# Will this change to a Trainium2 kernel pass its check?

The kernel runs 3 model parts in a row (bertl, olmo1, exaone) on the 8 cores of one Trainium2 chip. It is written with Tile and Bass and kept as a source tree under src/, which a build step joins into one file. The check builds it, runs it in the instruction-level simulator with the race detector on, and compares the outputs with a reference. The source before the change passes.

## The change

~~~diff
--- a/src/bertl/attention.py
+++ b/src/bertl/attention.py
@@ -1,6 +1,6 @@
 from src.bertl import plan
 from src.bertl.config import BV
-from src.common.banks import half_words, hold, keep_warm, turn, work
+from src.common.banks import hold, keep_warm, turn, work
 from src.common.kit import ACT, ALU, X
 UNITS = 12
 AHEAD = 3
@@ -20,7 +20,7 @@
             j, h = head_rows(i)
             t = i % 3
             k.pe.wait_ge(k.free[b], r)
-            keep_warm(k, b, (0, 3, 3, 4)[i] if i < 4 else 2)
+            keep_warm(k, b, (0, 3, 3, 4)[i] if i < 4 else 1)
             k.pe.matmul(k.bank[b][:, :384], k.t["q"][h, j, t * 128 : t * 128 + 128], k.t["k"][h, j, :], start=True, stop=True).then_inc(k.ready[b])
         u = i - AHEAD
         if 0 <= u < UNITS:
@@ -28,7 +28,7 @@
             k.pe.wait_ge(k.sem("b_scaled"), u + 1)
             k.pe.wait_ge(k.free[b], r)
             for a in range(3):
-                last = k.pe.transpose(half_words(k, b)[:, a * 128 : a * 128 + 128], k.t["p"][:, u % 4, a * 128 : a * 128 + 128], k.tab["ident"])
+                last = k.pe.matmul(k.bank[b][:, a * 128 : a * 128 + 128], k.t["p"][:, u % 4, a * 128 : a * 128 + 128], k.tab["ident"], start=True, stop=True)
             last.then_inc(k.ready[b])
         if u >= 3 and u % 3 == 0:
             mix_head(k, u // 3 - 1)
@@ -42,19 +42,18 @@
     for a in range(3):
         mm = k.pe.matmul(k.bank[b][h, :384], k.t["v"][:, a, hh * 64 : hh * 64 + 64], k.t["pt"][:, hh % 2, a, :], start=a == 0, stop=a == 2)
     mm.then_inc(k.ready[b] if hh % 2 else k.sem("b_mixed"))
-def copy_turned(k, engine, u):
+def copy_turned(k, u):
     b, r = turn(plan.T_ATT + u)
     hh, t = u // 3, u % 3
-    engine.wait_ge(k.ready[b], r + 1)
+    k.act.wait_ge(k.ready[b], r + 1)
     if hh >= 2:
         bm, rm = hold(plan.L_MIX)
-        engine.wait_ge(*((k.ready[bm], rm + 1) if hh % 2 else (k.sem("b_mixed"), 1)))
-    dst, src = k.t["pt"][:, hh % 2, :, t * 128 : t * 128 + 128], half_words(k, b)[:, :384].rearrange("p (a c) -> p a c", a=3)
-    copy = k.dve.tensor_copy(dst, src) if engine is k.dve else k.act.copy(dst, src)
-    copy.then_inc(k.free[b])
+        k.act.wait_ge(*((k.ready[bm], rm + 1) if hh % 2 else (k.sem("b_mixed"), 1)))
+    dst, src = k.t["pt"][:, hh % 2, :, t * 128 : t * 128 + 128], k.bank[b][:, :384].rearrange("p (a c) -> p a c", a=3)
+    k.act.copy(dst, src).then_inc(k.free[b])
 def dve(k):
     stat = k.t["stat"]
-    for i in range(UNITS + 4):
+    for i in range(UNITS + 1):
         if i < UNITS:
             b, r = work(plan.W_ATT + i)
             k.dve.wait_ge(k.ready[b], r + 1)
@@ -67,9 +66,6 @@
             p = k.t["p"][:, u % 4, :]
             k.dve.wait_ge(k.sem("b_inv"), u + 1)
             k.dve.tensor_scalar(p, p, stat[:, 2, u : u + 1], None, ALU.mult).then_inc(k.sem("b_scaled"))
-        u = i - 4
-        if u >= 0 and u % 2 == 0:
-            copy_turned(k, k.dve, u)
 def act(k):
     stat = k.t["stat"]
     for i in range(UNITS + 5):
@@ -81,8 +77,8 @@
                 k.act.wait_ge(k.ready[bt], rt + 1)
             k.act.activation(k.t["p"][:, i % 4, :], k.bank[b][:, :384], ACT.Exp, bias=stat[:, 0, i : i + 1], accum_out=stat[:, 1, i : i + 1]).then_inc(k.free[b])
         u = i - 4
-        if u >= 0 and u % 2 == 1 and u < UNITS:
-            copy_turned(k, k.act, u)
+        if 0 <= u < UNITS:
+            copy_turned(k, u)
         if i in (11, UNITS + 4):
             copy_mix(k, (i - 11) // 5)
 def copy_mix(k, j):
--- a/src/bertl/ffn.py
+++ b/src/bertl/ffn.py
@@ -1,6 +1,7 @@
 from src.bertl import plan
 from src.bertl.config import BD, BU, TOK
-from src.common.banks import hold, keep_warm, work
+from src.common import norms
+from src.common.banks import emptied, hold, keep_warm, work
 from src.common.kit import ACT, ALU
 from src.common.stream import fetched, rows_view, slot
 def up(k):
@@ -50,4 +51,8 @@
         op = k.dve.scalar_tensor_tensor(k.t["y"][:, m, :], k.bank[b][:, m % 4 * TOK : m % 4 * TOK + TOK], k.t["b_vec"][:, BD + m : BD + m + 1],
                                         k.t["x1n"][:, m, :], ALU.add, ALU.add)
         op.then_inc(k.free[b] if m % 4 == 3 else k.sem("b_y"))
+        if m % 4 == 3:
+            k.dve.wait_ge(k.sem("b_y"), m - m // 4)
+            k.dve.wait_ge(*emptied(k, hold, plan.L_DOWN + m // 4))
+            norms.add_tiles(k, k.t["y"][:, m - 3 : m + 1, :], k.t["fsum"][:, m // 4, :])
 
--- a/src/bertl/norm_a.py
+++ b/src/bertl/norm_a.py
@@ -5,6 +5,7 @@
 from src.common.kit import ACT, ALU, over_tiles
 def run(k):
     x1, root, vec = k.t["x1"], k.t["rstd"], k.t["b_vec"]
+    norms.mean(k, [k.t["fsum"][:, i, :] for i in range(2)], k.t["ones_f"][:], TOK, plan.L_NORM_A, 2)
     norms.center(k, x1[:], x1[:], 8, TOK, plan.L_NORM_A)
     norms.deviation(k, x1[:], k.t["sq"][:], root, k.t["ones_h"][:, 0, :], k.t["eps"][:, EPS : EPS + 1], 8, TOK, plan.L_NORM_A + 1, 0, emptied(k, hold, plan.L_NORM_A), warm=6)
     k.dve.wait_ge(k.sem("rooted"), 1)
--- a/src/bertl/norm_m.py
+++ b/src/bertl/norm_m.py
@@ -6,9 +6,7 @@
 def run(k):
     y, root, vec = k.t["y"], k.t["rstd"], k.t["b_vec"]
     k.act.preload_act_table_set(EXP_LN)
-    for m in range(8):
-        k.pe.wait_ge(*(emptied(k, hold, plan.L_DOWN + m // 4) if m % 4 == 3 else (k.sem("b_y"), m - m // 4 + 1)))
-        norms.mean_tile(k, y, k.t["ones_f"][:], 8, m, TOK, plan.L_NORM_M)
+    norms.mean(k, [k.t["fsum"][:, i, :] for i in range(2)], k.t["ones_f"][:], TOK, plan.L_NORM_M, 4)
     norms.center(k, y[:], y[:], 8, TOK, plan.L_NORM_M)
     norms.deviation(k, y[:], k.t["sq"][:], root, k.t["ones_h"][:, 0, :], k.t["eps"][:, EPS : EPS + 1], 8, TOK, plan.L_NORM_M + 1, 1, emptied(k, hold, plan.L_NORM_M))
     k.dve.wait_ge(k.sem("rooted"), 2)
--- a/src/bertl/oproj.py
+++ b/src/bertl/oproj.py
@@ -18,18 +18,16 @@
         b, r = work(plan.W_OUT + m)
         k.pe.wait_ge(k.free[b], r)
         if m == 0:
-            keep_warm(k, b, 10)
+            keep_warm(k, b, 2)
             k.pe.wait_ge(k.sem("r_b_mix"), ARRIVED)
         for kk in range(8):
             w = rows_view(slot(k, plan.N_O + kk // 4), 4, 1024)
             mm = k.pe.matmul(k.bank[b][:, :TOK], w[:, kk % 4, m * 128 : m * 128 + 128], mixr[:, :, kk // 2, kk % 2, :], start=kk == 0, stop=kk == 7)
         mm.then_inc(k.ready[b])
-        if m:
-            mean(k, m - 1)
         k.dve.wait_ge(k.ready[b], r + 1)
         k.dve.scalar_tensor_tensor(k.t["x1"][:, m, :], k.bank[b][:, :TOK], k.t["b_vec"][:, BO + m : BO + m + 1], k.t["xot"][:, m, :], ALU.add, ALU.add).then_inc(k.free[b])
-    mean(k, 7)
-def mean(k, m):
-    k.pe.wait_ge(*emptied(k, work, plan.W_OUT + m))
-    norms.mean_tile(k, k.t["x1"], k.t["ones_f"][:], 8, m, TOK, plan.L_NORM_A)
+        if m % 4 == 3:
+            for i in range(m - 3, m + 1):
+                k.dve.wait_ge(*emptied(k, work, plan.W_OUT + i))
+            norms.add_tiles(k, k.t["x1"][:, m - 3 : m + 1, :], k.t["fsum"][:, m // 4, :])
 
--- a/src/bertl/rows.py
+++ b/src/bertl/rows.py
@@ -1,6 +1,6 @@
 from src.bertl import plan
 from src.common.banks import half_words, turn
-from src.common.exchange import to_rank0
+from src.common.exchange import ARRIVED, to_rank0
 def run(k):
     b, r = turn(plan.T_ROWS)
     out = half_words(k, b)
@@ -11,7 +11,10 @@
     last.then_inc(k.ready[b])
     k.dve.wait_ge(k.ready[b], r + 1)
     k.dve.tensor_copy(k.t["y0_rows"][:], out[:96, :]).then_inc(k.free[b])
+def send(k):
+    b, r = turn(plan.T_ROWS)
     k.pool.wait_ge(k.free[b], r + 1)
+    k.pool.wait_ge(k.sem("r_o_n"), ARRIVED)
     to_rank0(k, lambda rank: own(k, rank), k.t["y0_rows"][:], "r_y0")
     k.act.wait_ge(k.free[b], r + 1)
     k.act.dma_start(out=own(k, 0), in_=k.t["y0_rows"][:]).then_inc(k.sem("y0_own"), 16)
--- a/src/common/arena.py
+++ b/src/common/arena.py
@@ -61,6 +61,7 @@
     "root2": (50176, [128, 2, 64], F32),
     "o_raw": (57856, [32, 128], BF),
     "trig_raw": (58112, [128, 2, 4, 2, 64], BF),
+    "fsum": (60416, [128, 2, 96], F32),
     "stat2": (50688, [128, 3, 8], F32),
     "part_o": (61440, [128, 2, 2048], BF),
     "recv_o": (39936, [128, 2, 2048], BF),
--- a/src/common/norms.py
+++ b/src/common/norms.py
@@ -1,12 +1,14 @@
 from src.common.banks import emptied, filled, hold, keep_warm
-from src.common.kit import ACT, ALU, over_tiles
-def mean_tile(k, x, ones, n, m, tok, u):
+from src.common.kit import ACT, ALU, X, over_tiles
+def add_tiles(k, x, out):
+    k.dve.tensor_reduce(out, x.rearrange("p m c -> p c m"), X, ALU.add).then_inc(k.sem("added"))
+def mean(k, sums, ones, tok, u, added):
     b, r = hold(u)
-    if m == 0:
-        k.pe.wait_ge(k.free[b], r)
-    mm = k.pe.matmul(k.bank[b][:, :tok], ones, x[:, m, :], start=m == 0, stop=m == n - 1)
-    if m == n - 1:
-        mm.then_inc(k.ready[b])
+    k.pe.wait_ge(k.free[b], r)
+    k.pe.wait_ge(k.sem("added"), added)
+    for i, s in enumerate(sums):
+        mm = k.pe.matmul(k.bank[b][:, :tok], ones, s, start=i == 0, stop=i == len(sums) - 1)
+    mm.then_inc(k.ready[b])
 def center(k, x, out, n, tok, u):
     b, r = hold(u)
     k.dve.wait_ge(*filled(k, hold, u))
--- a/src/olmo1/handoff.py
+++ b/src/olmo1/handoff.py
@@ -8,8 +8,11 @@
     y0, n0, root = k.t["y0"][:, :, 32:96], k.t["n0"], k.t["root2"]
     ones = k.t["ones_h"][:, 0, :]
     k.pe.wait_ge(k.sem("b_y0"), 8)
+    b, r = hold(plan.L_NORM)
+    k.pe.wait_ge(k.free[b], r)
     for m in range(8):
-        norms.mean_tile(k, y0, ones, 8, m, TOK, plan.L_NORM)
+        mm = k.pe.matmul(k.bank[b][:, :TOK], ones, y0[:, m, :], start=m == 0, stop=m == 7)
+    mm.then_inc(k.ready[b])
     norms.center(k, y0, n0[:], 8, TOK, plan.L_NORM)
     norms.deviation(k, n0[:], k.t["n0_sq"][:], root, ones, k.t["eps"][:, EPS : EPS + 1], 8, TOK, plan.L_NORM + 1, plan.NTH, emptied(k, hold, plan.L_NORM))
     k.dve.wait_ge(k.sem("rooted"), plan.NTH + 1)
--- a/src/olmo1/norm_m.py
+++ b/src/olmo1/norm_m.py
@@ -8,9 +8,9 @@
 def mean(k, half):
     x, u = k.t["x2"][:, :, half * 32 : half * 32 + 32], base("mean", half, ring=2)
     for t in (2 * half, 2 * half + 1):
-        k.pe.wait_ge(*emptied(k, work, base("sum", t)))
-    for m in range(16):
-        norms.mean_tile(k, x, k.t["ones_g"][:], 16, m, 32, u)
+        k.dve.wait_ge(*emptied(k, work, base("sum", t)))
+    norms.add_tiles(k, x, k.t["fsum"][:, 0, :32])
+    norms.mean(k, [k.t["fsum"][:, 0, :32]], k.t["ones_g"][:], 32, u, 5 + half)
     norms.center(k, x, k.t["c2"][:, half], 16, 32, u)
 def scale(k, half):
     c, root = k.t["c2"][:, half], k.t["root2"]
--- a/src/order.py
+++ b/src/order.py
@@ -10,11 +10,11 @@
     return out + [("mix", 1, 0), ("mix", 1, 1)]
 def ops(t):
     return [("op", t, n) for n in range(4)]
-MIDDLE = attention() + ops(2)[:3] + [("sum", 0)] + ops(2)[3:] + ops(3)[:3] + [("sum", 1)] + ops(3)[3:] + [("mean", 0), ("keys", 4), ("scale", 0), ("sum", 2), ("keys", 5), ("sum", 3), ("mean", 1)]
-MIDDLE += [("keys", 6), ("scale", 1), ("keys", 7)] + [("keys", j) for j in range(4)]
+MIDDLE = attention() + ops(2)[:3] + [("sum", 0)] + ops(2)[3:] + ops(3)[:3] + [("sum", 1)] + ops(3)[3:] + [("mean", 0), ("keys", 4), ("keys", 5), ("scale", 0)]
+MIDDLE += [("sum", 2), ("keys", 6), ("sum", 3), ("mean", 1), ("keys", 7), ("scale", 1)] + [("keys", j) for j in range(4)]
 G = [[(z, 1, i) for z in ("gate", "up")] for i in range(8)]
 D = [[("down", t, n) for n in range(4)] for t in range(4)]
-LAST = [(z, 0, i) for i in range(8) for z in ("gate", "up")] + D[0] + D[1][:2] + [("red", 0), ("hand_over",)] + D[1][2:] + [("rows", 0), *G[0]]
+LAST = [(z, 0, i) for i in range(8) for z in ("gate", "up")] + D[0] + D[1][:2] + [("red", 0), ("hand_over",)] + D[1][2:] + [("rows", 0)] + G[0]
 LAST += [("project",), G[1][0], ("head_norm",), G[1][1], ("rotate",), G[2][0], ("score",), G[2][1], ("red", 1), G[3][0], ("weights",), G[3][1], ("mix3",)]
 LAST += [*G[4], ("rows", 1), ("mixed",), ("o3",), *G[5], *G[6], ("x31",), G[7][0], ("x31_norm",), G[7][1], *D[2][:2], ("gu3",), *D[2][2:], D[3][0], ("d3",)]
 LAST += [*D[3][1:3], ("red", 2), D[3][3], ("fin",), ("rows", 2), ("fin_norm",), ("red", 3), ("rows", 3), ("fin_rows",)]
--- a/src/schedule.py
+++ b/src/schedule.py
@@ -95,10 +95,10 @@
     b_oproj.exchange(k)
     constants.to_columns(k, k.t["o_raw"], k.t["o_vec"], 32, "o_vec_in", 32, o_plan.T_VEC)
     o_trig.run(k)
-    o_fold.diagonals(k)
     e_setup.run(k)
     b_oproj.run(k)
     b_norm_a.run(k)
+    o_fold.diagonals(k)
     b_ffn.up(k)
     b_ffn.down(k)
     b_norm_m.run(k)
@@ -107,6 +107,7 @@
     b_rows.run(k)
     o_fold.run(k)
     o_qkv.run(k)
+    b_rows.send(k)
 STEPS = {"scores": o_attention.scores, "weigh": o_attention.weigh, "turned": o_attention.turned, "mix": o_attention.mix, "op": o_oproj.run}
 STEPS |= {"sum": o_oproj.add_up, "mean": o_norm_m.mean, "scale": o_norm_m.scale, "keys": e_keys.run}
 STEPS |= {"gate": o_gate_up.gate, "up": o_gate_up.up, "down": o_down.run, "red": o_reduce.run, "rows": o_reduce.rows}
~~~

## Review

The change places fsum at offset 60416 in src/common/arena.py, so this look is to find out which tiles lie near that offset and how large they are.

~~~text
$ cat -n src/common/arena.py | sed -n '1,80p'
1	from src.common.kit import BF, F32
2	SLOTS, SLOT = 15, 8192
3	CONST, RING = 0, 11264
4	WORK = RING + SLOTS * SLOT
5	END = WORK + 78592
6	SIZE = {BF: 2, F32: 4}
7	CONSTANTS = {
8	    "tab": (0, [128, 612], BF),
9	    "ones_f": (1248, [128, 128], F32),
10	    "ones_h": (1760, [128, 2, 128], BF),
11	    "eps": (2272, [128, 2], F32),
12	    "b_vec": (2304, [128, 86], F32),
13	    "b_raw": (2656, [86, 128], BF),
14	    "scaled_bq": (2912, [128, 2], F32),
15	    "y0": (3072, [128, 8, 96], BF),
16	    "y0_rows": (4608, [96, 1024], BF),
17	    "trig": (6656, [128, 2, 512], BF),
18	    "o_vec": (8704, [128, 32], F32),
19	    "e_vec": (8832, [128, 32], F32),
20	    "e_gain": (8960, [128, 2], F32),
21	    "turn": (8992, [128, 3, 128], F32),
22	    "mean64": (10528, [128, 128], F32),
23	    "hid3": (11040, [128, 4, 16], BF),
24	    "one_col": (11168, [128, 1], F32),
25	}
26	BERTL = {
27	    "tab_f": (0, [128, 612], F32),
28	    "xb": (2560, [128, 3, 1024], BF),
29	    "xo": (8704, [96, 1024], BF),
30	    "xt": (10752, [128, 8, 384], BF),
31	    "xot": (16896, [128, 8, 96], BF),
32	    "q": (18432, [128, 2, 384], BF),
33	    "k": (19968, [128, 2, 384], BF),
34	    "v": (21504, [128, 3, 256], BF),
35	    "p": (23040, [128, 4, 384], BF),
36	    "pt": (26112, [128, 2, 3, 384], BF),
37	    "stat": (30720, [128, 3, 12], F32),
38	    "mix": (30880, [128, 8, 2, 3, 16], BF),
39	    "mixr": (32416, [128, 8, 96], BF),
40	    "x1": (33952, [128, 8, 96], F32),
41	    "sq": (37024, [128, 8, 96], BF),
42	    "rstd": (38560, [128, 2, 96], F32),
43	    "h1": (39328, [128, 8, 96], BF),
44	    "x1n": (40864, [128, 8, 96], F32),
45	    "hid": (43936, [128, 32, 96], BF),
46	    "y": (50080, [128, 8, 96], F32),
47	}
48	OLMO1 = {
49	    "nt": (0, [128, 8, 8, 64], BF),
50	    "nord": (8192, [128, 8, 512], BF),
51	    "ab": (16384, [128, 2, 2, 512], BF),
52	    "diag_g": (18432, [128, 16, 128], BF),
53	    "q2": (20480, [128, 2, 512], BF),
54	    "k2": (22528, [128, 2, 512], BF),
55	    "v2": (24576, [128, 4, 256], BF),
56	    "p2": (26624, [128, 4, 512], BF),
57	    "pt2": (30720, [128, 2, 1280], BF),
58	    "n0": (53248, [128, 8, 64], F32),
59	    "n0_sq": (55296, [128, 8, 64], BF),
60	    "nb": (56320, [128, 8, 64], BF),
61	    "root2": (50176, [128, 2, 64], F32),
62	    "o_raw": (57856, [32, 128], BF),
63	    "trig_raw": (58112, [128, 2, 4, 2, 64], BF),
64	    "stat2": (50688, [128, 3, 8], F32),
65	    "part_o": (61440, [128, 2, 2048], BF),
66	    "recv_o": (39936, [128, 2, 2048], BF),
67	    "ht": (0, [128, 2, 8, 16, 32], BF),
68	    "hid2": (16384, [128, 8, 256], BF),
69	    "gate": (20480, [128, 2, 256], F32),
70	    "recv": (22528, [128, 2, 2048], BF),
71	    "part": (30720, [128, 2048], BF),
72	    "x2": (35840, [128, 16, 64], F32),
73	    "c2": (53248, [128, 2, 16, 32], F32),
74	    "sq2": (57344, [128, 2, 16, 32], BF),
75	    "hb": (59392, [128, 2, 16, 32], BF),
76	    "mix2": (48128, [128, 2, 512], BF),
77	    "y1t": (51200, [128, 4, 16, 16], BF),
78	    "rows0": (53248, [128, 2048], BF),
79	    "rows1": (57344, [128, 2048], BF),
80	    "rows2": (0, [128, 2048], BF),
~~~

fsum spans 60416 to 61184 (2*96*4 = 768 bytes); trig_raw ends at 60160, part_o starts at 61440, and hb (59392 to 61440) and rows1 (57344 to 61440) cover those bytes. This look is to find out which other tiles cover them and how the arena places tiles.

~~~text
$ cat -n src/common/arena.py | sed -n '80,150p'
80	    "rows2": (0, [128, 2048], BF),
81	    "rows3": (4096, [128, 2048], BF),
82	    "kt": (61440, [128, 8, 1024], BF),
83	    "ones_g": (77824, [128, 128], F32),
84	}
85	EXAONE = {
86	    "dup": (61440, [128, 2, 3, 128], F32),
87	    "cs_raw": (64512, [1, 2, 32], BF),
88	    "cs": (64640, [1, 2, 128], F32),
89	    "e_raw": (65664, [32, 128], BF),
90	    "gain_raw": (65920, [2, 2, 64], BF),
91	    "turn_sin": (66176, [128, 3, 128], F32),
92	    "x3e": (39936, [128, 8, 256], BF),
93	    "o3e": (44032, [128, 8, 256], BF),
94	    "qf": (48128, [128, 3, 16], F32),
95	    "qf_sq": (48320, [128, 48], F32),
96	    "root3": (48512, [128, 2, 48], F32),
97	    "qr": (48896, [128, 5, 16], BF),
98	    "qp": (49056, [128, 8, 4, 16], BF),
99	    "stat3": (50688, [64, 8], F32),
100	    "prod": (50816, [64, 4, 16], F32),
101	    "vn": (51072, [16, 64], BF),
102	    "d3e": (61440, [128, 8, 256], BF),
103	    "p3": (65536, [64, 1024], BF),
104	    "pt3": (67584, [128, 8, 64], BF),
105	    "diag": (68608, [64, 16, 64], F32),
106	    "mix3": (72704, [64, 64], F32),
107	    "mix3e": (72960, [64, 4, 64], BF),
108	    "mt3": (73472, [128, 2, 16], BF),
109	    "sq3": (73536, [128, 16, 16], F32),
110	    "part3": (74560, [128, 16], F32),
111	    "t3": (74624, [128, 16, 16], F32),
112	    "x31": (75648, [128, 16, 16], F32),
113	    "x31b": (76672, [128, 16, 16], BF),
114	    "o3m": (77184, [128, 256], BF),
115	    "d3m": (65536, [128, 256], BF),
116	    "y2": (66048, [128, 16, 16], BF),
117	    "y2_rows": (68608, [16, 2048], BF),
118	    "gate3": (78336, [128, 4, 16], F32),
119	    "one_row": (67712, [1, 128], F32),
120	}
121	def place(k):
122	    nc = k.nc
123	    base = (nc.sbuf_base + 31) // 32 * 32
124	    slab = nc.alloc_sbuf_tensor("slab", [128, END // 4], F32)
125	    areas = [(CONST, RING, CONSTANTS), (WORK, END, BERTL), (WORK, END, OLMO1), (WORK, END, EXAONE)]
126	    areas.append((RING, WORK, {f"slot{i}": (i * SLOT, [128, SLOT // 2], BF) for i in range(SLOTS)}))
127	    for start, end, plan in areas:
128	        for name, (at, shape, dtype) in plan.items():
129	            size = SIZE[dtype]
130	            for n in shape[1:]:
131	                size *= n
132	            assert start + at + size <= end, name
133	            k.t[name] = nc.alloc_sbuf_tensor_at(name, shape, dtype, offset=base + start + at)
~~~

This look is to find out which files stand behind the steps in src/schedule.py.

~~~text
$ cat -n src/schedule.py | sed -n '1,80p'
1	from concourse import mybir
2	from src.bertl import attention as b_attention
3	from src.bertl import ffn as b_ffn
4	from src.bertl import loads as b_loads
5	from src.bertl import norm_a as b_norm_a
6	from src.bertl import norm_m as b_norm_m
7	from src.bertl import oproj as b_oproj
8	from src.bertl import plan as b_plan
9	from src.bertl import qkv as b_qkv
10	from src.bertl import rows as b_rows
11	from src.bertl import turn_x as b_turn_x
12	from src.bertl.config import VECTORS as B_VECTORS
13	from src.bertl.config import tensors as b_tensors
14	from src.common import arena, banks, constants, stream
15	from src.common.exchange import ARRIVED, AT_RANK0, SENT, rows_sent
16	from src.common.kit import BF, CORES, Kit
17	from src.exaone import ffn as e_ffn
18	from src.exaone import final as e_final
19	from src.exaone import keys as e_keys
20	from src.exaone import loads as e_loads
21	from src.exaone import project_out as e_out
22	from src.exaone import query as e_query
23	from src.exaone import setup as e_setup
24	from src.exaone import softmax as e_softmax
25	from src.exaone import values as e_values
26	from src.olmo1 import attention as o_attention
27	from src.olmo1 import down as o_down
28	from src.olmo1 import fold as o_fold
29	from src.olmo1 import gate_up as o_gate_up
30	from src.olmo1 import handoff as o_handoff
31	from src.olmo1 import loads as o_loads
32	from src.olmo1 import norm_m as o_norm_m
33	from src.olmo1 import oproj as o_oproj
34	from src.olmo1 import plan as o_plan
35	from src.olmo1 import qkv as o_qkv
36	from src.olmo1 import reduce as o_reduce
37	from src.olmo1 import trig as o_trig
38	from src.olmo1.config import tensors as o_tensors
39	from src.order import ORDER
40	def run(tc, ins, outs):
41	    k = Kit(tc, ins, outs)
42	    nc = tc.nc
43	    arena.place(k)
44	    banks.place(k)
45	    pid = k.sp.partition_id()
46	    k.dram["y0"] = nc.dram_tensor("y0_rows_dram", [768, 1024], BF)
47	    rows = [k.t[f"rows{t}"] for t in range(4)]
48	    done = {(k.sem("r_y0"), AT_RANK0): [k.dram["y0"][:, :]], (k.sem("y0_own"), 16): [k.dram["y0"][:, :]], (k.sem("y2_done"), 1): [k.t["y2_rows"][:]]}
49	    for t in range(4):
50	        done[k.sem(f"r_y1_{t}"), AT_RANK0] = [rows[t][:]]
51	    rest = [t[:] for n, t in k.t.items() if n != "y2_rows"]
52	    with tc.tile_critical(name="layers", done=done | {(k.sem("end"), 1): rest + [k.psum[:]]}):
53	        body(k, pid)
54	    for arm in tc.SwitchCoreId([mybir.EngineType.SP], n=128):
55	        if arm.logical % CORES == 0:
56	            nc.sync.dma_start(out=outs[0][:, :], in_=k.dram["y0"][:, :])
57	            for t in range(4):
58	                if t == 3:
59	                    nc.sync.dma_start(out=outs[2][:, :], in_=k.t["y2_rows"][:])
60	                nc.sync.dma_start(out=outs[1][t * 128 : t * 128 + 128, :], in_=rows[t][:])
61	def body(k, pid):
62	    constants.fetch(k)
63	    constants.fetch_rows(k, k.act, k.t["b_raw"], [b_tensors(k)[n] for n in B_VECTORS], "b_vec_in")
64	    k.pool.wait_ge(k.sem("full1"), 32)
65	    constants.fetch_rows(k, k.pool, k.t["o_raw"], [o_tensors(k)[n] for n in ("g_a", "g_m")], "o_vec_in")
66	    o_loads.fetch_small(k)
67	    e_loads.fetch_small(k)
68	    loads = b_loads.weight_loads(k) + o_loads.weight_loads(k, e_loads.keys(k)) + e_loads.weight_loads(k)
69	    stream_loads(k, loads, pid)
70	    bertl(k)
71	    olmo1(k)
72	    for step in ORDER:
73	        STEPS[step[0]](k, *step[1:])
74	    end(k)
75	def stream_loads(k, loads, pid):
76	    b_loads.fetch_block_rows(k, pid)
77	    stream.issue(k, loads, 0, 2)
78	    b_loads.fetch_own_rows(k, pid)
79	    stream.issue(k, loads, 2, 10)
80	    k.sp.wait_ge(k.sem("r_b_mix"), ARRIVED)
~~~

The first lines of src/common/arena.py do not show how banks are reused. This look is to find out how turn, work, hold, emptied and filled count banks and semaphores.

~~~text
$ cat -n src/common/banks.py | sed -n '1,80p'
1	from src.common.kit import BF, F32
2	WORK, TURN, HOLD = (0, 1, 2, 3), (4, 5), (6, 7)
3	def work(u):
4	    return WORK[u % 4], u // 4
5	def turn(u):
6	    return TURN[u % 2], u // 2
7	def hold(u):
8	    return HOLD[u % 2], u // 2
9	def place(k):
10	    k.psum = k.nc.alloc_psum_tensor("psum", [128, 4096], F32)
11	    k.bank = [k.psum[:, b * 512 : b * 512 + 512] for b in range(8)]
12	    k.ready = [k.sem(f"ready{b}") for b in range(8)]
13	    k.free = [k.sem(f"free{b}") for b in range(8)]
14	def half_words(k, b):
15	    return k.bank[b].bitcast(BF)
16	def keep_warm(k, b, n):
17	    for _ in range(n):
18	        k.pe.matmul(k.bank[b], k.tab["ident"], k.t["tab"][:, :512], start=True, stop=True)
19	def filled(k, ring, u):
20	    b, r = ring(u)
21	    return k.ready[b], r + 1
22	def emptied(k, ring, u):
23	    b, r = ring(u)
24	    return k.free[b], r + 1
~~~

Lines 1 to 24 of src/common/banks.py answered: ring use u of work, turn and hold maps to ready and free counts u//4 or u//2. Hazards so far: fsum against hb and rows1; the count "added"; the r_o_n wait in b_rows.send. This look is to find the remaining steps of src/schedule.py.

~~~text
$ cat -n src/schedule.py | sed -n '75,145p'
75	def stream_loads(k, loads, pid):
76	    b_loads.fetch_block_rows(k, pid)
77	    stream.issue(k, loads, 0, 2)
78	    b_loads.fetch_own_rows(k, pid)
79	    stream.issue(k, loads, 2, 10)
80	    k.sp.wait_ge(k.sem("r_b_mix"), ARRIVED)
81	    stream.issue(k, loads, 10, 26)
82	    k.sp.wait_ge(k.sem("r_o_n"), ARRIVED)
83	    stream.issue(k, loads, 26, 32)
84	    k.sp.wait_ge(k.sem("r_o_h1"), ARRIVED)
85	    stream.issue(k, loads, 32, len(loads))
86	def bertl(k):
87	    constants.make(k)
88	    b_turn_x.block_positions(k)
89	    b_qkv.project_qk(k)
90	    constants.to_columns(k, k.t["b_raw"], k.t["b_vec"], 86, "b_vec_in", 160, b_plan.T_VEC)
91	    b_qkv.project_v(k)
92	    b_qkv.copy_out(k)
93	    b_turn_x.own_positions(k)
94	    b_attention.run(k)
95	    b_oproj.exchange(k)
96	    constants.to_columns(k, k.t["o_raw"], k.t["o_vec"], 32, "o_vec_in", 32, o_plan.T_VEC)
97	    o_trig.run(k)
98	    o_fold.diagonals(k)
99	    e_setup.run(k)
100	    b_oproj.run(k)
101	    b_norm_a.run(k)
102	    b_ffn.up(k)
103	    b_ffn.down(k)
104	    b_norm_m.run(k)
105	def olmo1(k):
106	    o_handoff.run(k)
107	    b_rows.run(k)
108	    o_fold.run(k)
109	    o_qkv.run(k)
110	STEPS = {"scores": o_attention.scores, "weigh": o_attention.weigh, "turned": o_attention.turned, "mix": o_attention.mix, "op": o_oproj.run}
111	STEPS |= {"sum": o_oproj.add_up, "mean": o_norm_m.mean, "scale": o_norm_m.scale, "keys": e_keys.run}
112	STEPS |= {"gate": o_gate_up.gate, "up": o_gate_up.up, "down": o_down.run, "red": o_reduce.run, "rows": o_reduce.rows}
113	STEPS |= {"hand_over": e_query.hand_over, "project": e_query.project, "head_norm": e_query.head_norm, "rotate": e_query.rotate}
114	STEPS |= {"score": e_softmax.score, "weights": e_softmax.weights, "mix3": e_values.mix, "mixed": e_values.mixed}
115	STEPS |= {"o3": e_out.attention_part, "x31": e_out.sum_attention, "x31_norm": e_out.after_attention, "gu3": e_ffn.run}
116	STEPS |= {"d3": e_out.ffn_part, "fin": e_out.sum_ffn, "fin_norm": e_final.run, "fin_rows": e_final.rows}
117	def end(k):
118	    k.pool.wait_ge(k.sem("sent"), SENT + 16 * 3)
119	    k.pool.wait_ge(k.sem("credits_out"), 64)
120	    for t in range(4):
121	        k.pool.wait_ge(k.sem(f"o_mid_sent{t}"), 16)
122	        k.pool.wait_ge(k.sem(f"o_sent{t}"), 16)
123	    rows_sent(k, 5)
124	    k.pool.sem_inc(k.sem("end"), 1)
~~~

Lines 86 to 109 of src/schedule.py answered: the old order puts diagonals before e_setup and the o projection. This look is to find out what the attention softmax and the turned copies wait on, since the turned copies on DVE move to ACT.

~~~text
$ cat -n src/bertl/attention.py | sed -n '1,80p'
1	from src.bertl import plan
2	from src.bertl.config import BV
3	from src.common.banks import half_words, hold, keep_warm, turn, work
4	from src.common.kit import ACT, ALU, X
5	UNITS = 12
6	AHEAD = 3
7	def run(k):
8	    pe(k)
9	    dve(k)
10	    act(k)
11	def head_rows(u):
12	    return u // 6, slice((u // 3 % 2) * 64, (u // 3 % 2) * 64 + 64)
13	def pe(k):
14	    for u in range(4):
15	        b, r = work(plan.W_QKV + u)
16	        k.pe.wait_ge(k.free[b], r + 1)
17	    for i in range(UNITS + AHEAD + 1):
18	        if i < UNITS:
19	            b, r = work(plan.W_ATT + i)
20	            j, h = head_rows(i)
21	            t = i % 3
22	            k.pe.wait_ge(k.free[b], r)
23	            keep_warm(k, b, (0, 3, 3, 4)[i] if i < 4 else 2)
24	            k.pe.matmul(k.bank[b][:, :384], k.t["q"][h, j, t * 128 : t * 128 + 128], k.t["k"][h, j, :], start=True, stop=True).then_inc(k.ready[b])
25	        u = i - AHEAD
26	        if 0 <= u < UNITS:
27	            b, r = turn(plan.T_ATT + u)
28	            k.pe.wait_ge(k.sem("b_scaled"), u + 1)
29	            k.pe.wait_ge(k.free[b], r)
30	            for a in range(3):
31	                last = k.pe.transpose(half_words(k, b)[:, a * 128 : a * 128 + 128], k.t["p"][:, u % 4, a * 128 : a * 128 + 128], k.tab["ident"])
32	            last.then_inc(k.ready[b])
33	        if u >= 3 and u % 3 == 0:
34	            mix_head(k, u // 3 - 1)
35	def mix_head(k, hh):
36	    for u in (3 * hh + 1, 3 * hh + 2):
37	        b, r = turn(plan.T_ATT + u)
38	        k.pe.wait_ge(k.free[b], r + 1)
39	    b, r = hold(plan.L_MIX + hh // 2)
40	    k.pe.wait_ge(k.free[b], r)
41	    h = slice(hh % 2 * 64, hh % 2 * 64 + 64)
42	    for a in range(3):
43	        mm = k.pe.matmul(k.bank[b][h, :384], k.t["v"][:, a, hh * 64 : hh * 64 + 64], k.t["pt"][:, hh % 2, a, :], start=a == 0, stop=a == 2)
44	    mm.then_inc(k.ready[b] if hh % 2 else k.sem("b_mixed"))
45	def copy_turned(k, engine, u):
46	    b, r = turn(plan.T_ATT + u)
47	    hh, t = u // 3, u % 3
48	    engine.wait_ge(k.ready[b], r + 1)
49	    if hh >= 2:
50	        bm, rm = hold(plan.L_MIX)
51	        engine.wait_ge(*((k.ready[bm], rm + 1) if hh % 2 else (k.sem("b_mixed"), 1)))
52	    dst, src = k.t["pt"][:, hh % 2, :, t * 128 : t * 128 + 128], half_words(k, b)[:, :384].rearrange("p (a c) -> p a c", a=3)
53	    copy = k.dve.tensor_copy(dst, src) if engine is k.dve else k.act.copy(dst, src)
54	    copy.then_inc(k.free[b])
55	def dve(k):
56	    stat = k.t["stat"]
57	    for i in range(UNITS + 4):
58	        if i < UNITS:
59	            b, r = work(plan.W_ATT + i)
60	            k.dve.wait_ge(k.ready[b], r + 1)
61	            k.dve.tensor_reduce(stat[:, 0, i : i + 1], k.bank[b][:, :384], X, ALU.max, negate=True).then_inc(k.sem("b_max"))
62	        u = i - 1
63	        if 0 <= u < UNITS:
64	            b, r = work(plan.W_ATT + u)
65	            k.dve.wait_ge(k.free[b], r + 1)
66	            k.dve.reciprocal(stat[:, 2, u : u + 1], stat[:, 1, u : u + 1]).then_inc(k.sem("b_inv"))
67	            p = k.t["p"][:, u % 4, :]
68	            k.dve.wait_ge(k.sem("b_inv"), u + 1)
69	            k.dve.tensor_scalar(p, p, stat[:, 2, u : u + 1], None, ALU.mult).then_inc(k.sem("b_scaled"))
70	        u = i - 4
71	        if u >= 0 and u % 2 == 0:
72	            copy_turned(k, k.dve, u)
73	def act(k):
74	    stat = k.t["stat"]
75	    for i in range(UNITS + 5):
76	        if i < UNITS:
77	            b, r = work(plan.W_ATT + i)
78	            k.act.wait_ge(k.sem("b_max"), i + 1)
79	            if i >= 4:
80	                bt, rt = turn(plan.T_ATT + i - 4)
~~~

Lines 7 to 80 of src/bertl/attention.py and the diff answered: PE waits for free of units 3*hh+1 and 3*hh+2 before a mix, and the exp of unit i waits for the transpose of unit i-4. With all copies on k.act, DVE in src/bertl/attention.py loses its waits on the turn banks. This look is to find out what src/bertl/oproj.py waits on for x1, and which semaphores order the exchange before it.

~~~text
$ cat -n src/bertl/oproj.py | sed -n '1,50p'
1	from src.bertl import plan
2	from src.bertl.config import BO, TOK
3	from src.common import norms
4	from src.common.banks import emptied, hold, keep_warm, work
5	from src.common.exchange import ARRIVED, scatter
6	from src.common.kit import ALU
7	from src.common.stream import fetched, rows_view, slot
8	def exchange(k):
9	    for j in range(2):
10	        b, r = hold(plan.L_MIX + j)
11	        k.pool.wait_ge(k.free[b], r + 1)
12	    scatter(k, k.t["mixr"][:], k.t["mix"][:].rearrange("p s j t c -> p s (j t c)"), "r_b_mix", "R p S f -> S p R f", first=True)
13	def run(k):
14	    mixr = k.t["mixr"][:].rearrange("p (b g) (j c) -> p b g j c", b=2, j=2)
15	    for i in range(2):
16	        fetched(k, k.pe, plan.N_O + i)
17	    for m in range(8):
18	        b, r = work(plan.W_OUT + m)
19	        k.pe.wait_ge(k.free[b], r)
20	        if m == 0:
21	            keep_warm(k, b, 10)
22	            k.pe.wait_ge(k.sem("r_b_mix"), ARRIVED)
23	        for kk in range(8):
24	            w = rows_view(slot(k, plan.N_O + kk // 4), 4, 1024)
25	            mm = k.pe.matmul(k.bank[b][:, :TOK], w[:, kk % 4, m * 128 : m * 128 + 128], mixr[:, :, kk // 2, kk % 2, :], start=kk == 0, stop=kk == 7)
26	        mm.then_inc(k.ready[b])
27	        if m:
28	            mean(k, m - 1)
29	        k.dve.wait_ge(k.ready[b], r + 1)
30	        k.dve.scalar_tensor_tensor(k.t["x1"][:, m, :], k.bank[b][:, :TOK], k.t["b_vec"][:, BO + m : BO + m + 1], k.t["xot"][:, m, :], ALU.add, ALU.add).then_inc(k.free[b])
31	    mean(k, 7)
32	def mean(k, m):
33	    k.pe.wait_ge(*emptied(k, work, plan.W_OUT + m))
34	    norms.mean_tile(k, k.t["x1"], k.t["ones_f"][:], 8, m, TOK, plan.L_NORM_A)
~~~

Lines 8 to 34 of src/bertl/oproj.py answered: exchange waits on k.pool for both mix banks, and each x1 tile is written on k.dve with free[b]. This look is to find out the engine and semaphores of mean and scale in src/olmo1/norm_m.py, which also writes hb over the bytes of fsum.

~~~text
$ cat -n src/olmo1/norm_m.py | sed -n '1,50p'
1	from src.common import norms
2	from src.common.banks import emptied, hold, work
3	from src.common.exchange import gather
4	from src.common.kit import ALU, over_tiles, over_tokens
5	from src.olmo1 import plan
6	from src.olmo1.config import EPS, GM
7	from src.order import base
8	def mean(k, half):
9	    x, u = k.t["x2"][:, :, half * 32 : half * 32 + 32], base("mean", half, ring=2)
10	    for t in (2 * half, 2 * half + 1):
11	        k.pe.wait_ge(*emptied(k, work, base("sum", t)))
12	    for m in range(16):
13	        norms.mean_tile(k, x, k.t["ones_g"][:], 16, m, 32, u)
14	    norms.center(k, x, k.t["c2"][:, half], 16, 32, u)
15	def scale(k, half):
16	    c, root = k.t["c2"][:, half], k.t["root2"]
17	    u, u_mean = base("scale", half, ring=2), base("mean", half, ring=2)
18	    norms.deviation(k, c, k.t["sq2"][:, half], root, k.t["ones_h"][:, 1, :], k.t["eps"][:, EPS : EPS + 1], 16, 32, u, plan.NTH + 1 + half, emptied(k, hold, u_mean))
19	    k.dve.wait_ge(k.sem("squared"), plan.NTH + 2 + half)
20	    k.dve.tensor_tensor(c, c, over_tokens(k.t["o_vec"][:, GM : GM + 16], 32), ALU.mult).then_inc(k.sem("o_normed"))
21	    k.dve.wait_ge(k.sem("rooted"), plan.NTH + 2 + half)
22	    k.dve.wait_ge(k.sem("o_normed"), half + 1)
23	    k.dve.tensor_tensor(k.t["hb"][:, half], c, over_tiles(root[:, 1, :32], 16), ALU.mult).then_inc(k.sem("o_hb"))
24	    k.pool.wait_ge(k.sem("o_hb"), half + 1)
25	    gather(k, k.t["ht"][:, half].rearrange("p s m c -> p s (m c)"), k.t["hb"][:, half].rearrange("p m c -> p (m c)"), f"r_o_h{half}", "R p f -> S p R f")
~~~

The listing of src/olmo1/norm_m.py does not show who writes x2. This look is to find out which engine runs add_up in src/olmo1/oproj.py and what it waits on.

~~~text
$ cat -n src/olmo1/oproj.py | sed -n '1,70p'
1	from src.common.banks import emptied, filled, hold, work
2	from src.common.exchange import ARRIVED, CREDIT, give_credit, scatter
3	from src.common.kit import ALU
4	from src.common.stream import fetched, rows_view, slot
5	from src.olmo1 import plan
6	from src.order import base
7	def run(k, t, n):
8	    b, r = work(base("op", t, n))
9	    if n == 0:
10	        fetched(k, k.pe, plan.N_O)
11	        for j in range(2):
12	            k.pe.wait_ge(*emptied(k, hold, base("mix", t // 2, j, ring=2)))
13	    k.pe.wait_ge(k.free[b], r)
14	    w = rows_view(slot(k, plan.N_O), 2, 2048)
15	    for j in range(2):
16	        mm = k.pe.matmul(k.bank[b], k.t["mix2"][:, j, t * 128 : t * 128 + 128], w[:, j, n * 512 : n * 512 + 512], start=j == 0, stop=j == 1)
17	    mm.then_inc(k.ready[b])
18	    engine = (k.act, k.dve)[n % 2]
19	    engine.wait_ge(k.ready[b], r + 1)
20	    if t >= 2 and n < 2:
21	        engine.wait_ge(k.sem(f"o_mid_sent{t - 2}"), 16)
22	    dst = k.t["part_o"][:, t % 2, n * 512 : n * 512 + 512]
23	    copy = k.act.copy(dst, k.bank[b]) if n % 2 == 0 else k.dve.tensor_copy(dst, k.bank[b])
24	    copy.then_inc(k.free[b])
25	    if n == 3:
26	        send(k, t)
27	def send(k, t):
28	    for n in range(4):
29	        k.pool.wait_ge(*emptied(k, work, base("op", t, n)))
30	    if t >= 2:
31	        k.pool.wait_ge(k.sem(f"r_o_mid_credit{t - 2}"), CREDIT)
32	    scatter(k, k.t["recv_o"][:, t % 2, :], k.t["part_o"][:, t % 2, :], f"r_o_mid{t}", "R (S c) f -> S (R c) f", sent=f"o_mid_sent{t}")
33	def add_up(k, t):
34	    b, r = work(base("sum", t))
35	    k.pe.wait_ge(k.sem(f"r_o_mid{t}"), ARRIVED)
36	    k.pe.wait_ge(k.free[b], r)
37	    for m in range(16):
38	        mm = k.pe.matmul(k.bank[b][:, m * 16 : m * 16 + 16], k.t["recv_o"][:, t % 2, m * 128 : m * 128 + 128], k.tab["sum16"], start=True, stop=True)
39	    mm.then_inc(k.ready[b])
40	    k.dve.wait_ge(k.ready[b], r + 1)
41	    ps = k.bank[b][:, :256].rearrange("p (z m c) -> p z m c", z=2, m=8)
42	    res = k.t["y0"][:, :, 32 + t * 16 : 48 + t * 16].unsqueeze(1).to_broadcast([128, 2, 8, 16])
43	    k.dve.tensor_tensor(k.t["x2"][:, :, t * 16 : t * 16 + 16].rearrange("p (z m) c -> p z m c", z=2), ps, res, ALU.add).then_inc(k.free[b])
44	    if t < 2:
45	        k.pool.wait_ge(*filled(k, work, base("sum", t)))
46	        give_credit(k, f"r_o_mid_credit{t}")
~~~

Lines 33 to 43 of src/olmo1/oproj.py and 8 to 25 of src/olmo1/norm_m.py answered: x2 is written on DVE, and hb is written on DVE in scale after the mean, so fsum and hb half 1 are ordered if center waits. This look is to find out what center and deviation wait on in src/common/norms.py.

~~~text
$ cat -n src/common/norms.py | sed -n '1,50p'
1	from src.common.banks import emptied, filled, hold, keep_warm
2	from src.common.kit import ACT, ALU, over_tiles
3	def mean_tile(k, x, ones, n, m, tok, u):
4	    b, r = hold(u)
5	    if m == 0:
6	        k.pe.wait_ge(k.free[b], r)
7	    mm = k.pe.matmul(k.bank[b][:, :tok], ones, x[:, m, :], start=m == 0, stop=m == n - 1)
8	    if m == n - 1:
9	        mm.then_inc(k.ready[b])
10	def center(k, x, out, n, tok, u):
11	    b, r = hold(u)
12	    k.dve.wait_ge(*filled(k, hold, u))
13	    k.dve.tensor_tensor(out, x, over_tiles(k.bank[b][:, :tok], n), ALU.subtract).then_inc(k.free[b])
14	def deviation(k, x, sq, root, ones, eps, n, tok, u, nth, centered, warm=0):
15	    k.act.wait_ge(*centered)
16	    k.act.activation(sq, x, ACT.Square).then_inc(k.sem("squared"))
17	    b, r = hold(u)
18	    ps = k.bank[b][:, :tok]
19	    k.pe.wait_ge(k.free[b], r)
20	    keep_warm(k, b, warm)
21	    k.pe.wait_ge(k.sem("squared"), nth + 1)
22	    for m in range(n):
23	        mm = k.pe.matmul(ps, ones, sq[:, m, :], start=m == 0, stop=m == n - 1)
24	    mm.then_inc(k.ready[b])
25	    rsqrt(k, ps, root[:, 0, :tok], root[:, 1, :tok], eps, filled(k, hold, u), k.free[b], emptied(k, hold, u), k.sem("rooted"))
26	def rsqrt(k, ps, log, out, eps, ready, free, freed, done):
27	    k.act.wait_ge(*ready)
28	    k.act.activation(log, ps, ACT.Ln, bias=eps).then_inc(free)
29	    k.act.wait_ge(*freed)
30	    k.act.activation(out, log, ACT.Exp, scale=-0.5).then_inc(done)
~~~

Lines 10 to 24 of src/common/norms.py answered: center waits on DVE for the filled mean bank, so each rewrite of fsum and hb half 1 comes after the PE read. They do not show the handoff. This look is to find out where the gather for r_o_n stands in src/olmo1/handoff.py and which engine it is on.

~~~text
$ cat -n src/olmo1/handoff.py | sed -n '1,40p'
1	from src.common import norms
2	from src.common.banks import emptied, hold
3	from src.common.exchange import gather
4	from src.common.kit import ALU, over_tiles
5	from src.olmo1 import plan
6	from src.olmo1.config import EPS, TOK
7	def run(k):
8	    y0, n0, root = k.t["y0"][:, :, 32:96], k.t["n0"], k.t["root2"]
9	    ones = k.t["ones_h"][:, 0, :]
10	    k.pe.wait_ge(k.sem("b_y0"), 8)
11	    for m in range(8):
12	        norms.mean_tile(k, y0, ones, 8, m, TOK, plan.L_NORM)
13	    norms.center(k, y0, n0[:], 8, TOK, plan.L_NORM)
14	    norms.deviation(k, n0[:], k.t["n0_sq"][:], root, ones, k.t["eps"][:, EPS : EPS + 1], 8, TOK, plan.L_NORM + 1, plan.NTH, emptied(k, hold, plan.L_NORM))
15	    k.dve.wait_ge(k.sem("rooted"), plan.NTH + 1)
16	    k.dve.tensor_tensor(k.t["nb"][:], n0[:], over_tiles(root[:, 1, :], 8), ALU.mult).then_inc(k.sem("o_nb"))
17	    k.pool.wait_ge(k.sem("o_nb"), 1)
18	    gather(k, k.t["nt"][:].rearrange("p s m c -> p s (m c)"), k.t["nb"][:].rearrange("p m c -> p (m c)"), "r_o_n", "R p f -> S p R f")
~~~

The same listings do not show the ffn. This look is to find out how src/bertl/ffn.py counts b_y and frees L_DOWN banks, which the new DVE waits of down depend on.

~~~text
$ cat -n src/bertl/ffn.py | sed -n '1,55p'
1	from src.bertl import plan
2	from src.bertl.config import BD, BU, TOK
3	from src.common.banks import hold, keep_warm, work
4	from src.common.kit import ACT, ALU
5	from src.common.stream import fetched, rows_view, slot
6	def up(k):
7	    for q in range(8):
8	        w = rows_view(slot(k, plan.N_UP + q), 8, 512)
9	        fetched(k, k.pe, plan.N_UP + q)
10	        for a in range(2):
11	            b, r = work(plan.W_UP + 2 * q + a)
12	            k.pe.wait_ge(k.free[b], r)
13	            if q + a == 0:
14	                keep_warm(k, b, 10)
15	                k.pe.wait_ge(k.sem("b_h1"), 8)
16	            for z in range(2):
17	                i = 2 * a + z
18	                for m in range(8):
19	                    mm = k.pe.matmul(k.bank[b][:, z * TOK : z * TOK + TOK], w[:, m, i * 128 : i * 128 + 128], k.t["h1"][:, m, :], start=m == 0, stop=m == 7)
20	            mm.then_inc(k.ready[b])
21	            k.act.wait_ge(k.ready[b], r + 1)
22	            for z in range(2):
23	                i = 4 * q + 2 * a + z
24	                op = k.act.activation(k.t["hid"][:, i, :], k.bank[b][:, z * TOK : z * TOK + TOK], ACT.Gelu_apprx_tanh, bias=k.t["b_vec"][:, BU + i : BU + i + 1])
25	            op.then_inc(k.free[b])
26	def down(k):
27	    banks = [hold(plan.L_DOWN + z) for z in range(2)]
28	    for b, r in banks:
29	        k.pe.wait_ge(k.free[b], r)
30	    for q in range(8):
31	        w = rows_view(slot(k, plan.N_DOWN + q), 4, 1024)
32	        fetched(k, k.pe, plan.N_DOWN + q)
33	        for a in range(2):
34	            b, r = work(plan.W_UP + 2 * q + a)
35	            k.pe.wait_ge(k.free[b], r + 1)
36	        for i in range(4):
37	            for m in range(8):
38	                out = k.bank[banks[m // 4][0]][:, m % 4 * TOK : m % 4 * TOK + TOK]
39	                mm = k.pe.matmul(out, w[:, i, m * 128 : m * 128 + 128], k.t["hid"][:, 4 * q + i, :], start=q + i + m % 4 == 0,
40	                                 stop=q == 7 and i == 3 and m % 4 == 3, skip_group_check=True)
41	                if q == 7 and i == 3 and m % 4 == 3:
42	                    mm.then_inc(k.ready[banks[m // 4][0]])
43	        if q < 7:
44	            mm.then_inc(k.sem("b_down_read"))
45	    k.dve.wait_ge(k.sem("b_x1n"), 8)
46	    for m in range(8):
47	        b, r = banks[m // 4]
48	        if m % 4 == 0:
49	            k.dve.wait_ge(k.ready[b], r + 1)
50	        op = k.dve.scalar_tensor_tensor(k.t["y"][:, m, :], k.bank[b][:, m % 4 * TOK : m % 4 * TOK + TOK], k.t["b_vec"][:, BD + m : BD + m + 1],
51	                                        k.t["x1n"][:, m, :], ALU.add, ALU.add)
52	        op.then_inc(k.free[b] if m % 4 == 3 else k.sem("b_y"))
~~~

Lines 26 to 52 of src/bertl/ffn.py answered: b_y reaches 3 and 6 before the two sums (m - m//4 at m = 3 and 7). The lines read found no missing wait and no cycle; fsum shares bytes with hb and rows1, and no listing shows the writes to rows1. The question left is how the changed kernel fares in the check.

## Verdict

1. The means of bertl and of olmo1/norm_m.py now sum on DVE into fsum, and PE multiplies those sums (two per bertl mean, one per half in olmo1); the handoff mean keeps its eight matmuls; the turned copies on DVE move to ACT; diagonals, row sends and keys move.
2. Bytes: fsum is 60416 to 61184 (2*96*4 = 768). trig_raw ends at 60160 and part_o and dup start at 61440. hb half 1 (59392+1024 = 60416) covers it, but scale writes hb on DVE after center waited for the mean bank (norms.py 12), so PE has read fsum.
3. Lost waits: ffn.py 52 gives b_y 3 and 6 before the sums at m = 3 and 7, plus the L_DOWN free; oproj.py 30 frees each x1 tile before its sum; add_up frees x2 on DVE. PE then waits for added 2, 4, 5 and 6, incremented by DVE in order.
4. Attention: copy u stands at ACT step u+4. PE's mix at step i needs copies up to i-4, and ACT step i needs score i, transpose i-4 and, for copies from unit 6 on, an earlier mix, all issued earlier on PE: no cycle. b_mixed and ready still guard pt.
5. Pool's r_o_n wait follows its own gather (handoff.py 18), so no cycle.
6. Weightiest: fsum under hb, closed by step 2.

Forecast: passes.

## The check

~~~text
tile_stack_bertl_olmo1_exaone.py: 47 modules, 1749 lines
Relative error of output 0 in the simulator: 2.944e-03
Relative error of output 1 in the simulator: 5.674e-03
Relative error of output 2 in the simulator: 8.576e-03
1 passed
~~~

## What the pass rests on

The check passed, with relative errors of 2.944e-03, 5.674e-03 and 8.576e-03. Safety likely rests most on the "added" counts that PE waits for before it reads fsum. This patch is to find out whether a threshold one lower in src/bertl/norm_m.py leaves the second half of fsum unordered.

The count 4 in src/bertl/norm_m.py makes PE wait for the second DVE sum of y before it multiplies fsum. With 3, PE may read fsum half 1 while DVE has yet to rewrite it. The bank wait does not help: L_NORM_M is 6 and L_DOWN is 4, both bank 6, whose free count comes from y tiles 0 to 3; the second sum follows tile 7. The half still holds the norm_a sum written through fsum, so the race detector should report the read by PE against the write by DVE.

~~~diff
--- a/src/bertl/norm_m.py
+++ b/src/bertl/norm_m.py
@@ -6,7 +6,7 @@
 def run(k):
     y, root, vec = k.t["y"], k.t["rstd"], k.t["b_vec"]
     k.act.preload_act_table_set(EXP_LN)
-    norms.mean(k, [k.t["fsum"][:, i, :] for i in range(2)], k.t["ones_f"][:], TOK, plan.L_NORM_M, 4)
+    norms.mean(k, [k.t["fsum"][:, i, :] for i in range(2)], k.t["ones_f"][:], TOK, plan.L_NORM_M, 3)
     norms.center(k, y[:], y[:], 8, TOK, plan.L_NORM_M)
     norms.deviation(k, y[:], k.t["sq"][:], root, k.t["ones_h"][:, 0, :], k.t["eps"][:, EPS : EPS + 1], 8, TOK, plan.L_NORM_M + 1, 1, emptied(k, hold, plan.L_NORM_M))
     k.dve.wait_ge(k.sem("rooted"), 2)
~~~

Data race: the race detector likely raises RaceCondition on fsum half 1, between the PE matmul of the y mean and the DVE tensor_reduce that follows y tile 7.

~~~text
tile_stack_bertl_olmo1_exaone.py: 47 modules, 1749 lines
E   concourse.bass_interp.WorkerRaceCondition: Worker process crashed during simulation: 1 (exit code 1), 2 (exit code 1), 3 (exit code 1), 4 (exit code 1), 5 (exit code 1), 6 (exit code 1), 7 (exit code 1), 8 (exit code 1)
E   Worker 1 raised bass_rust.RaceCondition: Single-core race (core 0)
E   WRITE(timed_kernel/fsum_146) without proper synchronization with prior op READ(timed_kernel/fsum_146) which is PE instruction #791, but this WRITE is only synchronized with PE instructions through #789.
E   Prior Instruction I-1677 :  PE Matmult out=[dt.float32@psum_set+3072:[[4096, 128], [1, 96]]] in=[dt.float32@timed_kernel/fsum_146_set+96:[[192, 128], [1, 96]], dt.float32@timed_kernel/ones_f_95_set:[[128, 128], [1, 128]]] start_tensor_calc=False stop_tensor_calc=True tile_size=(128, 128) tile_position=(0, 0)  update:S[ready6]++1 layer=timed_kernel
E   Current Instruction I-1672 : DVE TensorReduce wait:S[free7]>=3 out=[dt.float32@timed_kernel/fsum_146_set+96:[[192, 128], [1, 96]]] in=[dt.float32@timed_kernel/y_130_set+384:[[768, 128], [1, 96], [96, 4]]] op=AluOpType.add axis=AxisListType.X  update:S[added]++1 layer=timed_kernel
E   Prior READ AP: PhysicalAccessPattern(ap=[[192, 128], [1, 96]], offset=96, dtype=dt.float32, dynamic_ap_info=None, memref='timed_kernel/fsum_146', memsetref='timed_kernel/fsum_146_set', shape_register=None, bass_ap=None)
E   Current WRITE AP: PhysicalAccessPattern(ap=[[192, 128], [1, 96]], offset=96, dtype=dt.float32, dynamic_ap_info=None, memref='timed_kernel/fsum_146', memsetref='timed_kernel/fsum_146_set', shape_register=None, bass_ap=None)
E   Shadow view of prior READ:506
E   Shadow view of current WRITE:506
E   Prior Instruction Traceback:
E     File "test_sim_stack_bertl_olmo1_exaone.py", line 1161, in test_tile_stack_bertl_olmo1_exaone
E       _rtest()
E     File "test_sim_stack_bertl_olmo1_exaone.py", line 867, in test_tile_stack_bertl_olmo1_exaone
E       _ret = tile_stack_bertl_olmo1_exaone_kernel(tc, ins, outs)
E     File "src/main.py:6, in tile_stack_bertl_olmo1_exaone_kernel
E       schedule__run(tc, ins, outs)
E     File "src/schedule.py:53, in schedule__run
E       schedule__body(k, pid)
E     File "src/schedule.py:70, in schedule__body
E       schedule__bertl(k)
E     File "src/schedule.py:104, in schedule__bertl
E       bertl_norm_m__run(k)
E     File "src/bertl/norm_m.py:9, in bertl_norm_m__run
E       common_norms__mean(k, [k.t["fsum"][:, i, :] for i in range(2)], k.t["ones_f"][:], bertl_config__TOK, bertl_plan__L_NORM_M, 3)
E     File "src/common/norms.py:10, in common_norms__mean
E       mm = k.pe.matmul(k.bank[b][:, :tok], ones, s, start=i == 0, stop=i == len(sums) - 1)
E   Current Instruction Traceback:
E     File "test_sim_stack_bertl_olmo1_exaone.py", line 1161, in test_tile_stack_bertl_olmo1_exaone
E       _rtest()
E     File "test_sim_stack_bertl_olmo1_exaone.py", line 867, in test_tile_stack_bertl_olmo1_exaone
E       _ret = tile_stack_bertl_olmo1_exaone_kernel(tc, ins, outs)
E     File "src/main.py:6, in tile_stack_bertl_olmo1_exaone_kernel
E       schedule__run(tc, ins, outs)
E     File "src/schedule.py:53, in schedule__run
E       schedule__body(k, pid)
E     File "src/schedule.py:70, in schedule__body
E       schedule__bertl(k)
E     File "src/schedule.py:103, in schedule__bertl
E       bertl_ffn__down(k)
E     File "src/bertl/ffn.py:57, in bertl_ffn__down
...
E     File "src/common/norms.py:4, in common_norms__add_tiles
E       k.dve.tensor_reduce(out, x.rearrange("p m c -> p c m"), common_kit__X, common_kit__ALU.add).then_inc(k.sem("added"))
E   caused by RuntimeError: in instruction I-1672: OpDebugInfo(OpDebugInfoData { op_name: None, tensorizer_id: None, filename: Some("tile_stack_bertl_olmo1_exaone.py"), lineno: Some(432), bass_funcname: Some("common_norms__add_tiles"), kernel_name: Some("test_tile_stack_bertl_olmo1_exaone:timed_kernel"), 
E   (The other workers' errors are in this exception's `raised`, and on stderr.)
1 failed
~~~

## Why

In src/bertl/ffn.py, DVE adds four y tiles at a time into a half of fsum, and each sum increments "added". norms.mean in src/common/norms.py makes PE wait on that semaphore before its matmuls read fsum; src/bertl/norm_m.py passes the count 4, reached with the second y sum. The changed kernel passed. With 3 in place of 4, the run ended in RaceCondition: the DVE TensorReduce wrote fsum at offset 96 without synchronization with the PE Matmult that read it. This isolates that one count; the runs do not isolate the counts 2, 5 and 6, the bytes shared with hb and rows1, the ACT copies or the moved steps. In these runs, the y mean on PE held where PE had waited for the DVE writes of what it read, and failed where the count stopped one sum short.

Read before the verdict: src/common/arena.py:1-80, src/common/arena.py:80-150, src/schedule.py:1-80, src/common/banks.py:1-80, src/schedule.py:75-145, src/bertl/attention.py:1-80, src/bertl/oproj.py:1-50, src/olmo1/norm_m.py:1-50, src/olmo1/oproj.py:1-70, src/common/norms.py:1-50, src/olmo1/handoff.py:1-40, src/bertl/ffn.py:1-55.
